# Will this change to a Trainium2 kernel pass its check?

The kernel runs 4 model parts in a row (lintf, samvit, mingru, tinystar) on the 8 cores of one Trainium2 chip. It is written with Tile and Bass and kept as a source tree under src/, which a build step joins into one file. The check builds it, runs it in the instruction-level simulator with the race detector on, and compares the outputs with a reference. The source before the change passes.

## The change

~~~diff
--- a/src/schedule.py
+++ b/src/schedule.py
@@ -58,7 +58,7 @@
             warm.spin(p, 0, 10)
             rows = exchange.swap(p, "rows", t("l.pair")[:, 0, :], t("l.pair")[:, 1, :], y)
             p.stream.through("s.far", after=rows.here)
-        with p.section("samvit"):
+        with p.section("samvit_mingru_tinystar"):
             s_attend.ahead(p)
             s_attend.prepare(p)
             qk, v = s_attend.stage(p, side)
@@ -71,9 +71,8 @@
             exchange.to_first(p, "y0", [(p.gathered["y0"], t("l.pair")[:, 1, :])], None)
             halves = exchange.scatter(p, "halves", t("s.halves"), t("s.part"), part, "R (m S j) c -> S (R m j) c", m=4, j=4)
             p.stream.through("m.gate", after=halves.here)
-        with p.section("mingru_tinystar"):
             p.act.engine.preload_act_table(FN.Silu)
-            piece, y1 = m_windows.stage(p, None)
+            piece, y1 = m_windows.stage(p, halves.there)
             pieces = exchange.gather(p, "pieces", t("m.pieces"), t("m.piece").rearrange("p k r -> p (k r)"), piece)
             p.stream.through("m.wo", after=pieces.here)
             ready = ahead(p)
~~~

## Review

Nothing has been printed yet except the change, which merges the section mingru_tinystar into samvit and passes halves.there to m_windows.stage. How does src/schedule.py order the sections, the exchanges and the stream around the changed lines?

~~~text
$ cat -n src/schedule.py | sed -n '1,80p'
1	from contextlib import ExitStack
2	from src.common import consts, exchange, outputs, slots, warm
3	from src.common.isa import ALU, FN
4	from src.common.program import Program
5	from src.lintf import attend as l_attend
6	from src.lintf import loads as l_loads
7	from src.lintf import mix as l_mix
8	from src.lintf import mlp as l_mlp
9	from src.lintf import plan as l_plan
10	from src.mingru import loads as m_loads
11	from src.mingru import mlp as m_mlp
12	from src.mingru import plan as m_plan
13	from src.mingru import scan as m_scan
14	from src.mingru import windows as m_windows
15	from src.samvit import attend as s_attend
16	from src.samvit import loads as s_loads
17	from src.samvit import mlp as s_mlp
18	from src.samvit import plan as s_plan
19	from src.samvit import scores as s_scores
20	from src.tinystar import attend as t_attend
21	from src.tinystar import keys as t_keys
22	from src.tinystar import loads as t_loads
23	from src.tinystar import mlp as t_mlp
24	from src.tinystar import plan as t_plan
25	from src.tinystar import query as t_query
26	from src.tinystar import total as t_total
27	PLAN = [*consts.PLAN, *slots.PLAN, *l_plan.PLAN, *s_plan.PLAN, *m_plan.PLAN, *t_plan.PLAN]
28	def fill(p, core):
29	    first, second = s_loads.batches(p, core)
30	    m_own, m_late = m_loads.batches(p)
31	    vec, kn, vn, t_first, t_late = t_loads.batches(p, core)
32	    small, gates, wo = m_own[:1], m_own[1:4], m_own[4:]
33	    gate, up, down = m_late
34	    for batches in (first, second, gates, [kn], small, [vec], [gate, up], wo, [down], t_first, [vn], t_late):
35	        p.stream.add(batches)
36	def ahead(p):
37	    ready = m_scan.ahead(p)
38	    t_query.ahead(p)
39	    p.dve.tensor_scalar(p.t("t.eighth"), p.t("t.rows")[0:2, :], 0.125, None, ALU.mult)
40	    return ready
41	def run(tc, ins, outs):
42	    with ExitStack() as stack, tc.manual_schedule():
43	        p = Program(tc, ins, outs, PLAN, stack)
44	        t, nc = p.t, p.nc
45	        p.stream.add(l_loads.batches(p))
46	        side = nc.vector.snap(nc.vector.partition_id() // 4)
47	        p.gathered = slots.gathered(p)
48	        with p.section("lintf"):
49	            p.stream.through("l.rows2")
50	            core = nc.sync.partition_id()
51	            fill(p, core)
52	            consts.make(p)
53	            nc.gpsimd.remote_dma_hostgen_rebase()
54	            k, mine = l_attend.stage(p)
55	            states = exchange.gather(p, "states", t("l.states"), t("l.mine").rearrange("p j f -> p (j f)"), mine)
56	            p.stream.through("s.rows", after=states.here)
57	            y = l_mlp.stage(p, l_mix.stage(p, k, states))
58	            warm.spin(p, 0, 10)
59	            rows = exchange.swap(p, "rows", t("l.pair")[:, 0, :], t("l.pair")[:, 1, :], y)
60	            p.stream.through("s.far", after=rows.here)
61	        with p.section("samvit"):
62	            s_attend.ahead(p)
63	            s_attend.prepare(p)
64	            qk, v = s_attend.stage(p, side)
65	            m_windows.prepare(p)
66	            mT = s_scores.stage(p, qk, v)
67	            heads = exchange.swap(p, "heads", t("s.other"), t("s.mT").rearrange("p j r -> p (j r)"), mT)
68	            p.stream.through("s.down1", after=heads.here)
69	            s_mlp.early(p, mT)
70	            part = s_mlp.stage(p, heads)
71	            exchange.to_first(p, "y0", [(p.gathered["y0"], t("l.pair")[:, 1, :])], None)
72	            halves = exchange.scatter(p, "halves", t("s.halves"), t("s.part"), part, "R (m S j) c -> S (R m j) c", m=4, j=4)
73	            p.stream.through("m.gate", after=halves.here)
74	        with p.section("mingru_tinystar"):
75	            p.act.engine.preload_act_table(FN.Silu)
76	            piece, y1 = m_windows.stage(p, None)
77	            pieces = exchange.gather(p, "pieces", t("m.pieces"), t("m.piece").rearrange("p k r -> p (k r)"), piece)
78	            p.stream.through("m.wo", after=pieces.here)
79	            ready = ahead(p)
80	            t_keys.turn(p, range(0, 12), (4, 5, 6, 7), t_keys.double(p))
~~~

Lines 61 and 74 open the two sections that the diff makes one, and line 76 holds the None that it replaces by halves.there. What does p.section do at entry and exit, above all in ordering?

~~~text
$ cat -n src/common/program.py | sed -n '1,80p'
1	from contextlib import contextmanager
2	from src.common.arena import Arena
3	from src.common.lanes import EPOCH, Lane
4	from src.common.stream import Stream
5	class Bank:
6	    def __init__(self, ap):
7	        self.ap, self.free = ap, None
8	class Program:
9	    def __init__(self, tc, ins, outs, plan, stack):
10	        self.tc, self.nc = tc, tc.nc
11	        nc = tc.nc
12	        self.ins = {k: v[tuple(slice(None) for _ in v.shape)] for k, v in ins.items()}
13	        self.outs = [v[:, :] for v in outs]
14	        engines = dict(pe=nc.tensor, act=nc.scalar, dve=nc.vector, pool=nc.gpsimd)
15	        self.lanes = {k: Lane(k, e, tc.alloc_semaphore("lane_" + k)) for k, e in engines.items()}
16	        self.pe, self.act, self.dve, self.pool = (self.lanes[k] for k in engines)
17	        self.arena = Arena(tc, plan, stack)
18	        self.pairs = self.arena.pairs
19	        self.bank = [Bank(self.pairs[i // 2][:, i % 2, :]) for i in range(8)]
20	        self.stream = Stream(self)
21	        self.entered = False
22	    def t(self, name):
23	        return self.arena.ap(name)
24	    @contextmanager
25	    def section(self, name):
26	        done = {}
27	        EPOCH[0] += 1
28	        with self.tc.tile_critical(name=name, done=done):
29	            for lane in self.lanes.values():
30	                lane.begin()
31	            for bank in self.bank:
32	                bank.free = None
33	            self.stream.begin()
34	            self.foreign = []
35	            yield
36	            self.stream.finish(done)
37	            for sem, count, ap in self.foreign:
38	                done.setdefault((sem, count), []).append(whole(ap))
39	            for lane in self.lanes.values():
40	                assert lane.covered, f"{name}: the last instructions of {lane.name} raise nothing"
41	                if lane.count:
42	                    done.setdefault((lane.sem, lane.count), []).extend(whole(a) for a in lane.touched.values())
43	def whole(ap):
44	    t = ap.tensor
45	    return t[tuple(slice(None) for _ in t.shape)]
~~~

The diff changes the second argument of m_windows.stage from None to halves.there, and the schedule lines do not show its use. What does m_windows.stage do with that argument, and which tiles does it read and write on which engines?

~~~text
$ cat -n src/mingru/windows.py | sed -n '1,80p'
1	from src.common.isa import ALU, FN
2	from src.common.mm import chain
3	from src.common.turn import bf16, turn
4	from src.common.vectors import FOUR
5	from src.mingru import config as C
6	N = C.OWN
7	def prepare(p):
8	    t, ident = p.t, p.t("ident")
9	    p.pool.tensor_tensor(t("m.fold"), ident[:, 0:64], ident[:, 64:128], ALU.add)
10	    p.pool.tensor_copy(t("m.order")[:, 0 : C.CRIT], ident[:N, C.REST : C.ROWS])
11	    p.pool.tensor_copy(t("m.order")[:, C.CRIT : C.ROWS], ident[:N, 0 : C.REST])
12	def stage(p, halves):
13	    t, fold, src = p.t, p.t("m.fold"), p.t("s.halves")
14	    low, twin, high = p.bank[0], p.bank[1], p.bank[2]
15	    a = chain(p, low.ap[:N, :], [(fold, src[:, 0:512])], [halves, low.free])
16	    b = chain(p, twin.ap[:N, :], [(fold, src[:, 0:512])], twin.free)
17	    c = chain(p, high.ap[:N, 0:256], [(fold, src[:, 512:768])], high.free)
18	    y = p.dve.after(a).tensor_copy(t("m.y1")[:, 0:512], low.ap[:N, :])
19	    total, root = t("m.total")[:, 0:1], t("m.total")[:, 1:2]
20	    s = p.act.after(b).activation(t("m.junk"), twin.ap[:N, :], FN.Square, accum_out=total)
21	    s = p.dve.after(s).tensor_scalar(root, total, 1.0 / C.WIDTH, C.EPS, ALU.mult, ALU.add)
22	    s = p.pool.after(s).tensor_tensor(root, root, t("half")[:N, :], ALU.pow)
23	    xn = p.dve.after(y, s).scalar_tensor_tensor(t("m.xn"), t("m.y1")[:, 0:512], root, t("m.ga"), ALU.mult, ALU.mult)
24	    c = p.act.after(c).copy(t("m.y1")[:, 512:768], high.ap[:N, 0:256])
25	    (m,) = turn(p, t("m.xn"), (3,), (FOUR,), xn)
26	    turned = bf16(p.bank[3])[:, 0 : 4 * N].rearrange("p (k r) -> p k r", k=4)
27	    piece = p.dve.after(m).tensor_copy(t("m.piece"), turned[:, :, 0 : C.SENT])
28	    low.free, twin.free, high.free, p.bank[3].free = y, s, c, piece
29	    return piece, c
~~~

Program.section calls stream.begin at entry and stream.finish at exit, which the merge removes between samvit and mingru_tinystar. What do begin, through and finish do in src/common/stream.py?

~~~text
$ cat -n src/common/stream.py | sed -n '1,80p'
1	from src.common.isa import F32
2	from src.common.lanes import Mark
3	RING = 32
4	IN_FLIGHT = 4_000_000
5	LARGE = 60_000
6	class Batch:
7	    def __init__(self, name, loads, queue="sync"):
8	        self.name, self.loads, self.queue = name, loads, queue
9	class Stream:
10	    def __init__(self, program):
11	        self.nc = program.nc
12	        self.ring = [program.tc.alloc_semaphore(f"load{i}") for i in range(RING)]
13	        self.order, self.issued = [], 0
14	        self.begin()
15	    def begin(self):
16	        self.count, self.live, self.done, self.flying = [0] * RING, {}, [], []
17	    def add(self, batches):
18	        self.order += batches
19	    def through(self, name, after=None):
20	        self.hold(after)
21	        while True:
22	            batch = self.order.pop(0)
23	            self.issue(batch)
24	            if batch.name == name:
25	                return
26	    def hold(self, mark):
27	        if mark is not None:
28	            self.nc.sync.wait_ge(mark.sem, mark.count)
29	    def issue(self, batch):
30	        large = size_of(batch.loads[0][0]) >= LARGE
31	        groups = [[load] for load in batch.loads] if large else [batch.loads]
32	        self.live[batch.name] = [self.load(group, getattr(self.nc, batch.queue)) for group in groups]
33	    def load(self, loads, engine):
34	        slot = self.issued % RING
35	        self.issued += 1
36	        if self.count[slot]:
37	            engine.wait_ge(self.ring[slot], self.count[slot])
38	        self.count[slot] += 16 * len(loads)
39	        mark = Mark(self.ring[slot], self.count[slot])
40	        if engine is self.nc.sync:
41	            self.make_room(sum(size_of(dst) for dst, _ in loads), mark)
42	        for dst, src in loads:
43	            engine.dma_start(out=dst, in_=src).then_inc(self.ring[slot], 16)
44	        self.done += [(mark, dst) for dst, _ in loads]
45	        return mark
46	    def make_room(self, size, mark):
47	        while self.flying and sum(n for n, _ in self.flying) + size > IN_FLIGHT:
48	            _, oldest = self.flying.pop(0)
49	            self.nc.sync.wait_ge(oldest.sem, oldest.count)
50	        self.flying.append((size, mark))
51	    def mark(self, *names):
52	        return [self.live.get(n) for n in names]
53	    def finish(self, done):
54	        for mark, ap in self.done:
55	            t = ap.tensor
56	            done.setdefault((mark.sem, mark.count), []).append(t[tuple(slice(None) for _ in t.shape)])
57	def size_of(ap):
58	    n = 4 if ap.dtype == F32 else 2
59	    for k in ap.shape:
60	        n *= k
61	    return n
~~~

A hazard: line 23 of windows.py reads m.ga without a stream mark. Which batch loads m.ga, and on which queue, in src/mingru/loads.py?

~~~text
$ cat -n src/mingru/loads.py | sed -n '1,60p'
1	from src.common.stream import Batch
2	from src.common.vectors import pieces, tall_loads, tiled
3	from src.mingru import config as C
4	def batches(p):
5	    i, t = (lambda n: p.ins["mingru_" + n]), p.t
6	    plain = lambda name, src: Batch("m." + name, pieces(t("m." + name), i(src).rearrange("(k p) n -> p k n", p=128), 0, i(src).shape[0] // 128, 4))
7	    split = lambda name, src: Batch("m." + name, pieces(t("m." + name), tiled(i(src)), 0, 4, 1))
8	    w = lambda name, src: Batch("m." + name, [(t("m." + name), tiled(i(src)))])
9	    row = lambda n: i(n).rearrange("(a n) -> a n", a=1)
10	    small = Batch("m.vec", tall_loads([i("b_u"), i("b_f")], t("m.vec")) + [
11	        (t("m.rows"), row("b_o")),
12	        (t("m.ga"), row("g_a").to_broadcast([C.OWN, C.WIDTH])),
13	        (t("m.gm"), row("g_m").to_broadcast([C.ROWS, C.WIDTH])),
14	    ])
15	    own = [small, w("wf", "w_f"), w("wu", "w_u"), w("wy", "w_y"), plain("wo", "w_o")]
16	    return own, [split("gate", "w_mgate"), split("up", "w_mup"), plain("down", "w_mdown")]
~~~

Line 39 of schedule.py likewise reads t.rows on DVE without a mark of its own. Which batch of src/tinystar/loads.py loads t.rows, and on which queue?

~~~text
$ cat -n src/tinystar/loads.py | sed -n '1,60p'
1	import numpy as np
2	from concourse import bass
3	from src.common.stream import Batch
4	from src.common.vectors import tall_loads, tiled, wide_loads
5	from src.tinystar import config as C
6	def cache(p, core, name, tile):
7	    src = p.ins[f"tinystar_{name}_past"].rearrange("(m s j) o n e -> m s j (o n) e", m=3, s=8)
8	    loads = []
9	    for m in range(3):
10	        mine = src[m, bass.ds(core, 1), :, :, :].rearrange("s j n e -> (s j) n e")
11	        rows = slice(4 * m, 4 * m + 4)
12	        for part, first, deep in ((tile[0:64, rows, :, :], 0, 6), (tile[64:128, rows, 0:5, :], 384, 5)):
13	            keys = mine[:, first : first + 64 * deep, :].rearrange("j (p t) e -> p j t e", t=deep)
14	            loads.append((part, keys))
15	    return loads
16	def selection():
17	    out = np.zeros((8, 12, 96), np.float32)
18	    for r in range(8):
19	        for i in range(12):
20	            out[r, i, 32 * (i // 4) + 4 * r + i % 4] = 1
21	    return out
22	def batches(p, core):
23	    i, t = (lambda n: p.ins["tinystar_" + n]), p.t
24	    split = lambda tile, src: list(zip((tile[:, 0:4], tile[:, 4:6]), tiled(i(src), joined=True)))
25	    plain = lambda name, src: Batch("t." + name, [(t("t." + name), i(src).rearrange("(k p) n -> p k n", p=128))])
26	    row = lambda n: i(n).rearrange("(a n) -> a n", a=1)
27	    table = p.nc.inline_tensor(selection(), name="row_selection")
28	    own = [
29	        Batch("t.vec", wide_loads([i(n) for n in C.WIDE], t("t.wide")) + tall_loads([i(n) for n in C.TALL], t("t.tall")) + wide_loads([i("b_up")], t("t.bias")) + [
30	            (t("t.rows")[0:1, :], row("b_o")),
31	            (t("t.rows")[1:2, :], row("b_down")),
32	            (t("t.rows")[2:3, 0:64], row("b_k")),
33	            (t("t.rows")[2:3, 64:128], row("b_k")),
34	            (t("t.rows")[3:4, 0:64], row("b_v")),
35	            (t("t.pick"), table[bass.ds(core, 1), :, :].rearrange("a i n -> (a i) n")),
36	        ]),
37	        Batch("t.kn", cache(p, core, "k", t("t.kn"))),
38	        Batch("t.vn", cache(p, core, "v", t("t.vn"))),
39	    ]
40	    first = [Batch("t.wq", split(t("t.wq"), "w_q")), Batch("t.wk", split(t("t.wk")[:, :, 0, :], "w_k")), Batch("t.wv", split(t("t.wv"), "w_v"))]
41	    return *own, first, [plain("wo", "w_o"), Batch("t.up", [(t("t.up"), tiled(i("w_up")))]), Batch("t.down", [(t("t.down"), tiled(i("w_down")))])]
~~~

The loads files show m.ga in batch m.vec and t.rows in batch t.vec. Stream.mark returns marks by batch name, and windows.py asks for none. In which lines of src/ does a stream.mark for m.vec or t.vec occur?

~~~text
$ grep -rnE 'mark\(.*"[mt]\.vec"|\.live|m\.ga|m\.vec' src
src/tinystar/query.py:11:    columns(p, t("t.cols"), parts, 3, p.stream.mark("t.vec"), p.act)
src/tinystar/query.py:14:    pool.after(p.stream.mark("t.vec")).tensor_copy(t("t.sel"), t("t.pick"))
src/schedule.py:73:            p.stream.through("m.gate", after=halves.here)
src/common/stream.py:16:        self.count, self.live, self.done, self.flying = [0] * RING, {}, [], []
src/common/stream.py:32:        self.live[batch.name] = [self.load(group, getattr(self.nc, batch.queue)) for group in groups]
src/common/stream.py:52:        return [self.live.get(n) for n in names]
src/mingru/windows.py:23:    xn = p.dve.after(y, s).scalar_tensor_tensor(t("m.xn"), t("m.y1")[:, 0:512], root, t("m.ga"), ALU.mult, ALU.mult)
src/mingru/mlp.py:35:        for b, w in ((gb, t("m.gate")), (ub, t("m.up"))):
src/mingru/mlp.py:38:                m = chain(p, p.bank[b].ap[:, n * rows : n * rows + rows], [(w[:, k, j * 128 : j * 128 + 128], t("m.h2T")[:, k, :]) for k in range(4)], [h2, p.stream.mark("m.gate", "m.up"), p.bank[b].free])
src/mingru/plan.py:6:        ("m.vec", (2, 128), BF16),
src/mingru/plan.py:9:        ("m.ga", (64, 512), BF16),
src/mingru/plan.py:21:        ("m.gate", (128, 4, 1536), BF16),
src/mingru/loads.py:10:    small = Batch("m.vec", tall_loads([i("b_u"), i("b_f")], t("m.vec")) + [
src/mingru/loads.py:12:        (t("m.ga"), row("g_a").to_broadcast([C.OWN, C.WIDTH])),
src/mingru/scan.py:7:    m = columns(p, t("m.cols")[:, 0:2], [(t("m.vec"), [slice(0, 128)])], 2, p.stream.mark("m.vec"), p.act)
~~~

Line 70 of schedule.py takes part from samvit's mlp stage, and line 72 scatters it as halves. What do the engines wait on in samvit's mlp stage, up to part, and is any wait on the m.vec load among them?

~~~text
$ cat -n src/samvit/mlp.py | sed -n '1,70p'
1	from src.common.gelu import up_gelu
2	from src.common.isa import ALU, FN
3	from src.common.mm import bias_row, chain
4	from src.common.norm import centred_halves, statistics
5	from src.common.turn import bf16, scaled, turn
6	from src.common.vectors import SIX
7	from src.common.warm import spin
8	from src.samvit import config as C
9	RESIDUAL, PARTIAL = 1, 2
10	def halves(p, pair):
11	    return [p.pairs[pair][:, 0, :], p.pairs[pair][:, 1, 0:256]]
12	def early(p, mT):
13	    t, x = p.t, p.t("s.x").rearrange("p a f -> p (a f)")
14	    for c, out in enumerate(halves(p, RESIDUAL)):
15	        cols = C.COLS[c]
16	        steps = [(t("ident"), x[:, C.CHUNKS[c]]), bias_row(p, t("s.rows"), C.ROW_O, cols, 128)]
17	        steps += [(t("s.mT")[:, k, :], t("s.own")[:, k, cols], mT) for k in range(3)]
18	        chain(p, out, steps, [p.bank[2].free, p.bank[3].free], part="first")
19	def projected(p, heads):
20	    t = p.t
21	    other = t("s.other").rearrange("p (k r) -> p k r", k=3)
22	    for c, out in enumerate(halves(p, RESIDUAL)):
23	        x1 = chain(p, out, [(other[:, k, :], t("s.far")[:, k, C.COLS[c]]) for k in range(3)], [heads.there, p.stream.mark("s.far")], part="next")
24	    return x1
25	def norm(p, x1):
26	    t, cols = p.t, p.t("s.cols")
27	    row = p.pairs[RESIDUAL][:, :, :].rearrange("p a f -> p (a f)")[:, 0:768]
28	    root = statistics(p, row, C.COLS, t("stat"), t("mean"), t("root")[:, 0:1], C.EPS, x1)
29	    xn = centred_halves(p, t("s.xn"), p.pairs[RESIDUAL][:, :, :], t("mean"), t("root")[:, 0:1], t("root")[:, 1:2], root)
30	    turned = turn(p, t("s.xn"), (6, 0), (SIX[4:6], SIX[0:4]), xn)
31	    marks = []
32	    for lane, bank, m0, tiles in ((p.dve, 0, turned[1], range(0, 4)), (p.act, 6, turned[0], range(4, 6))):
33	        for n, k in enumerate(tiles):
34	            m = scaled(p, lane, t("s.h2T")[:, k, :], bf16(p.bank[bank])[:, n * 128 : n * 128 + 128],
35	                       C.column(cols, C.TILES_M, k, C.GAIN_M), C.column(cols, C.TILES_M, k, C.BIAS_M), m0)
36	        p.bank[bank].free = m
37	        marks.append(m)
38	    xh = p.act.after(xn).activation(t("s.xh"), row, FN.Copy, scale=0.5)
39	    return marks, xh
40	def stage(p, heads):
41	    t = p.t
42	    p.act.engine.preload_act_table(FN.Gelu_apprx_tanh)
43	    x1 = projected(p, heads)
44	    spin(p, 4, 6)
45	    h2, xh = norm(p, x1)
46	    p.stream.through("t.vec", after=h2[0])
47	    hid = up_gelu(p, t("s.hid"), t("s.h2T"), t("s.up"), t("s.cols"), C.BIAS_UP, (0, 1, 6, 7), h2, [p.stream.mark("s.up0", "s.up1", "s.up2")] * 3)
48	    for c, out in enumerate(halves(p, PARTIAL)):
49	        steps = [bias_row(p, t("s.half"), C.ROW_DOWN, C.COLS[c], 128)]
50	        steps += [(t("s.hid")[:, j, :], t("s.down")[:, j, C.COLS[c]], hid[j], p.stream.mark(f"s.down{j // 6}")) for j in range(12)]
51	        m = chain(p, out, steps, p.bank[4 + c].free)
52	        m = p.dve.after(m, xh).tensor_tensor(t("s.part")[:, C.COLS[c]], out, t("s.xh")[:, C.COLS[c]], ALU.add)
53	    return m
~~~

Lines 46 of samvit/mlp.py and 12 of mingru/loads.py put the m.ga load in samvit, and no printed wait orders it before windows.py line 23; line 39 of schedule.py is like it for t.rows. The lines of src/ read so far do not show what a tile_critical orders inside itself. Which pages of docs/ describe tile_critical, its done map and the race detector?

~~~text
$ grep -rnE 'tile_critical|race detector|fresh=|manual_schedule' docs
(library or docs, not printed)
~~~

The grep pointed to docs/trainium-docs/programming-models/02-tile.md, lines 118 to 140, which say that Tile makes no instruction of a critical section's body wait for another one of that body. What does the page say of done entries?

~~~text
$ cat -n docs/trainium-docs/programming-models/02-tile.md | sed -n '114,168p'
(library or docs, not printed)
~~~

The page says that with done= Tile holds back later code that relies on what the body did with a listed tile until the value listed for that tile is reached; stream.finish had listed the tiles of m.vec. Does any line of src/ put a stream mark on DVE, Pool or ACT before windows.py line 23?

~~~text
$ grep -rnE '(dve|pool|act|lane)\.after\(.*(mark\(|ready)|lane = .*after|def columns|def up_gelu|add_dep|wait_ge|tc\.' src
src/tinystar/query.py:14:    pool.after(p.stream.mark("t.vec")).tensor_copy(t("t.sel"), t("t.pick"))
src/tinystar/query.py:27:        lane = p.pe.after(mark, p.bank[bank].free)
src/tinystar/query.py:38:    p.doubled = p.dve.after(p.stream.mark("t.wk")).tensor_copy(t("t.wk")[:, :, 1, :], t("t.wk")[:, :, 0, :])
src/tinystar/query.py:72:            lane = p.pe.after(v, p.bank[bank].free)
src/tinystar/query.py:81:    p.bank[bank].free = p.dve.after(m, p.stream.mark("t.vn")).tensor_copy(dst, src)
src/tinystar/attend.py:14:            lane = p.pe.after(q, k, p.bank[2 + 2 * g].free, p.bank[3 + 2 * g].free)
src/tinystar/attend.py:30:        lane = p.pe.after(m, bank.free)
src/tinystar/attend.py:41:            lane = p.pe.after(m, p.stream.mark("t.vn"), v if j == 5 else None, p.bank[MIX].free)
src/tinystar/attend.py:52:        lane = p.pe.after(d, bank.free)
src/tinystar/residual.py:14:            lane = p.pe.after(bank.free)
src/tinystar/keys.py:8:            lane = p.pe.after(ready, bank.free)
src/samvit/scores.py:9:        lane = p.pe.after(qk)
src/samvit/scores.py:31:        lane = p.pe.after(marks[j], bank.free)
src/samvit/scores.py:50:            lane = p.pe.after(turned[par], v, p.bank[MIX].free)
src/schedule.py:42:    with ExitStack() as stack, tc.manual_schedule():
src/schedule.py:100:        with tc.If(core == 0):
src/common/mm.py:4:        lane = p.pe.after(ready, marks)
src/common/turn.py:11:            lane = p.pe.after(ready, p.bank[b].free)
src/common/norm.py:6:        m = dve.after(ready).bn_stats(stat[:rows, i, :], part)
src/common/norm.py:22:    m = p.act.after(ready).activation(junk, x, FN.Square, accum_out=total[:rows, :])
src/common/warm.py:6:        lane = p.pe.after(after, p.bank[bank].free)
src/common/arena.py:37:        nc = self.nc = tc.nc
src/common/stream.py:12:        self.ring = [program.tc.alloc_semaphore(f"load{i}") for i in range(RING)]
src/common/stream.py:28:            self.nc.sync.wait_ge(mark.sem, mark.count)
src/common/stream.py:37:            engine.wait_ge(self.ring[slot], self.count[slot])
src/common/stream.py:49:            self.nc.sync.wait_ge(oldest.sem, oldest.count)
src/common/lanes.py:22:                self.engine.wait_ge(m.sem, m.count)
src/common/vectors.py:26:def columns(p, cols, parts, bank, ready, lane):
src/common/gelu.py:4:def up_gelu(p, hid, xT, w, cols, bias, ring, ready, landed, per_bank=PER_BANK, plain=False):
src/common/gelu.py:14:                lane = p.pe.after(ready, landed[g // per_bank], bank.free)
src/common/thin.py:5:            lane = p.pe.after(ready, marks, None if onto else bank.free)
src/common/thin.py:12:        lane = p.pe.after(mark)
src/common/exchange.py:11:    return [p.tc.alloc_semaphore(f"{name}_{end}", fresh=True) for end in ("in", "out")]
src/common/exchange.py:38:        pool.wait_ge(ready.sem, ready.count)
src/common/exchange.py:50:            pool.wait_ge(m.sem, m.count)
src/common/program.py:10:        self.tc, self.nc = tc, tc.nc
src/common/program.py:11:        nc = tc.nc
src/common/program.py:15:        self.lanes = {k: Lane(k, e, tc.alloc_semaphore("lane_" + k)) for k, e in engines.items()}
src/common/program.py:28:        with self.tc.tile_critical(name=name, done=done):
src/mingru/scan.py:16:    a = p.act.after(mf, columns_ready).activation(th, f, FN.Tanh, bias=cols[:, 2:3], scale=0.5)
(42 lines in all)
~~~

Still open is whether columns in src/common/vectors.py, reached with p.act, waits on its marks on DVE as well, which would order the t.rows read of schedule.py line 39. On which engine does columns wait?

~~~text
$ cat -n src/common/vectors.py | sed -n '1,60p'
1	from src.common.isa import BF16
2	def every(step, k, start=0):
3	    return slice(start + k, start + 128 * step, step)
4	FOUR = [every(4, k) for k in range(4)]
5	SIX = [every(6, k) for k in range(6)]
6	JOINED = FOUR + [every(2, k, 512) for k in range(2)]
7	REPEATED = FOUR + [every(2, k) for k in range(2)]
8	def hidden(tiles):
9	    return [every(tiles, k) for k in range(tiles)]
10	def tiled(src, joined=False):
11	    if joined:
12	        return [src[0:512, :].rearrange("(p k) n -> p k n", k=4), src[512:768, :].rearrange("(p k) n -> p k n", k=2)]
13	    return src.rearrange("(p k) n -> p k n", p=128)
14	def pieces(tile, src, first, last, step):
15	    return [(tile[:, k : k + step, :], src[:, k : k + step, :]) for k in range(first, last, step)]
16	def wide_loads(vectors, stack):
17	    return [(stack[i : i + 1, : v.shape[0]], v.rearrange("(a n) -> a n", a=1)) for i, v in enumerate(vectors)]
18	def tall_loads(vectors, stack):
19	    loads, at = [], 0
20	    for v in vectors:
21	        n = v.shape[0] // 128
22	        loads.append((stack[at : at + n, :], v.rearrange("(a n) -> a n", n=128)))
23	        at += n
24	    assert at == stack.shape[0]
25	    return loads
26	def columns(p, cols, parts, bank, ready, lane):
27	    dst = p.bank[bank].ap.bitcast(BF16)
28	    at, todo = 0, [(stack, s) for stack, slices in parts for s in slices]
29	    for i, (stack, s) in enumerate(todo):
30	        rows = stack.shape[0]
31	        step = rows + rows % 2
32	        lane_ = p.pe.after(ready, p.ident_ready, p.bank[bank].free)
33	        m = (lane_ if i == len(todo) - 1 else lane_.quiet).transpose(dst[:, at : at + rows], stack[:, s], p.t("ident")[:rows, :rows])
34	        at += step
35	    src = dst[:, 0:at]
36	    out = lane.after(m).copy(cols[:, 0:at], src) if lane is p.act else lane.after(m).tensor_copy(cols[:, 0:at], src)
37	    p.bank[bank].free = out
38	    return out
~~~

Columns waits for its marks on PE (vectors.py line 32), and the list of 42 lines (40 printed) showed no stream mark on DVE before windows.py line 23. The open question left for the check: is the m.ga read against its load reported as a data race?

## Verdict

1. The change removes the boundary between samvit and mingru_tinystar and makes the fold matmul on PE wait for halves.there (windows.py line 15).
2. Batch m.vec loads m.ga (mingru/loads.py lines 10 to 14). By fill's order, samvit/mlp.py line 46 issues it on the sync queue.
3. Before: stream.finish listed that load in done, and Tile made the next section's m.ga reader wait (02-tile.md). Now load and read are in one body, and Tile adds no wait between them.
4. windows.py line 23 reads m.ga on DVE and names y and s in its after, not m.vec. Those come from the fold matmuls, hence halves.there; halves depends on part, whose printed waits name s.far, s.up and s.down, not m.vec. The m.vec mark stands later, in scan.py line 7, on PE. DMA write and DVE read are unordered: this likely fires and weighs most.
5. schedule.py line 39 reads t.rows on DVE; columns waits for t.vec on PE (vectors.py line 32), so it is likely a second race.
6. Ring counts continue rising, and ring reuse waits first (stream.py line 37). No cycle was seen. An unwritten read is the less likely outcome.

Forecast: data race.

## The check

~~~text
tile_stack_lintf_samvit_mingru_tinystar.py: 46 modules, 1580 lines
E   concourse.bass_interp.WorkerRaceCondition: Worker process crashed during simulation: 1 (exit code 1), 2 (exit code 1), 3 (exit code 1), 4 (exit code 1), 5 (exit code 1), 7 (exit code 1), 8 (exit code 1)
E   Worker 1 raised bass_rust.RaceCondition: Single-core race (core 0)
E   READ(timed_kernel/m.ga_142) without proper synchronization with prior op WRITE(timed_kernel/m.ga_142) that updates load17 to 176, but this READ only waited on load17 >= 112. The prior op is SDMA packets on HWDGE queue of SP (qSPDynamicHW) engines 0,1,2,3,4,5,6,7,8,9,10,11,12,13,14,15 (#61 on engine 0).
E   Prior Instruction I-1708 :  SP DMACopy out=[dt.bfloat16@timed_kernel/m.ga_142_set:[[512, 64], [1, 512]]] in=[dt.bfloat16@mingru_g_a_set:[[0, 64], [1, 512]]] queue=qSPDynamicHW mode=Copy oob_is_err=True cce_op=AluOpType.bypass single_packet=False ant_dge_precooked=False  update:S[load17]+=16 layer=timed_kernel
E   Current Instruction I-2332 : DVE TensorScalarPtr wait:S[load2]>=48 out=[dt.bfloat16@timed_kernel/m.xn_2331_set:[[512, 64], [1, 512]]] in=[dt.bfloat16@timed_kernel/m.y1_2319_set:[[768, 64], [1, 512]], dt.float32@timed_kernel/m.total_2321_set+1:[[2, 64], [1, 1]], dt.bfloat16@timed_kernel/m.ga_142_set:[[512, 64], [1, 512]]] op0=AluOpType.mult reverse0=False op1=AluOpType.mult reverse1=False apply_transpose=False is_tensor_scalar_addr=False is_scalar_tensor_tensor=True is_tensor_tensor_scan=False negate_second_output=False  update:S[lane_dve]++1 layer=timed_kernel
E   Prior WRITE AP: PhysicalAccessPattern(ap=[[512, 64], [1, 512]], offset=0, dtype=dt.bfloat16, dynamic_ap_info=None, memref='timed_kernel/m.ga_142', memsetref='timed_kernel/m.ga_142_set', shape_register=None, bass_ap=None)
E   Current READ AP: PhysicalAccessPattern(ap=[[512, 64], [1, 512]], offset=0, dtype=dt.bfloat16, dynamic_ap_info=None, memref='timed_kernel/m.ga_142', memsetref='timed_kernel/m.ga_142_set', shape_register=None, bass_ap=None)
E   Shadow view of prior WRITE:814
E   Shadow view of current READ:814
E   Prior Instruction Traceback:
E     File "test_sim_stack_lintf_samvit_mingru_tinystar.py", line 1161, in test_tile_stack_lintf_samvit_mingru_tinystar
E       _rtest()
E     File "test_sim_stack_lintf_samvit_mingru_tinystar.py", line 867, in test_tile_stack_lintf_samvit_mingru_tinystar
E       _ret = tile_stack_lintf_samvit_mingru_tinystar_kernel(tc, ins, outs)
E     File "src/main.py:16, in tile_stack_lintf_samvit_mingru_tinystar_kernel
E       schedule__run(tc, ins, outs)
E     File "src/schedule.py:70, in schedule__run
E       part = samvit_mlp__stage(p, heads)
E     File "src/samvit/mlp.py:46, in samvit_mlp__stage
E       p.stream.through("t.vec", after=h2[0])
E     File "src/common/stream.py:23, in through
E       self.issue(batch)
E     File "src/common/stream.py:32, in issue
E       self.live[batch.name] = [self.load(group, getattr(self.nc, batch.queue)) for group in groups]
E     File "src/common/stream.py:43, in load
E       engine.dma_start(out=dst, in_=src).then_inc(self.ring[slot], 16)
E   Current Instruction Traceback:
E     File "test_sim_stack_lintf_samvit_mingru_tinystar.py", line 1161, in test_tile_stack_lintf_samvit_mingru_tinystar
E       _rtest()
E     File "test_sim_stack_lintf_samvit_mingru_tinystar.py", line 867, in test_tile_stack_lintf_samvit_mingru_tinystar
E       _ret = tile_stack_lintf_samvit_mingru_tinystar_kernel(tc, ins, outs)
E     File "src/main.py:16, in tile_stack_lintf_samvit_mingru_tinystar_kernel
E       schedule__run(tc, ins, outs)
E     File "src/schedule.py:75, in schedule__run
E       piece, y1 = mingru_windows__stage(p, halves.there)
E     File "src/mingru/windows.py:23, in mingru_windows__stage
E       xn = p.dve.after(y, s).scalar_tensor_tensor(t("m.xn"), t("m.y1")[:, 0:512], root, t("m.ga"), common_isa__ALU.mult, common_isa__ALU.mult)
E     File "src/common/lanes.py:38, in <lambda>
E       return lambda *args, **how: self.issue(op, True, args, how)
E     File "src/common/lanes.py:30, in issue
E       inst = getattr(self.engine, op)(*args, **how)
E   caused by RuntimeError: in instruction I-2332: OpDebugInfo(OpDebugInfoData { op_name: None, tensorizer_id: None, filename: Some("tile_stack_lintf_samvit_mingru_tinystar.py"), lineno: Some(94), bass_funcname: Some("common_lanes__Lane.issue"), kernel_name: Some("test_tile_stack_lintf_samvit_mingru_tinystar:timed_kernel"), 
E   (The other workers' errors are in this exception's `raised`, and on stderr.)
1 failed
~~~

## Finding the cause

The check reports a race: the DVE read of m.ga had waited on load17 only up to 112, while the load brings it to 176. The same lack may hold for t.kn, read by the keys stage. What does src/tinystar/keys.py read, on which engines and after which marks?

~~~text
$ cat -n src/tinystar/keys.py | sed -n '1,40p'
1	from src.common.turn import bf16
2	def turn(p, seqs, banks, ready=None):
3	    t = p.t
4	    for n, b in enumerate(seqs):
5	        bank = p.bank[banks[n % len(banks)]]
6	        dst = bf16(bank)[:, 0:384]
7	        for i in range(3):
8	            lane = p.pe.after(ready, bank.free)
9	            src = t("t.kn")[:, b, 2 * i : 2 * i + 2, :].rearrange("p j e -> p (j e)")
10	            m = (lane if i == 2 else lane.quiet).transpose(dst[:, i * 128 : i * 128 + 128], src, t("ident"))
11	        out = t("t.kT")[:, b, :, :].rearrange("p i n -> p (i n)")
12	        bank.free = p.dve.after(m).tensor_copy(out, dst) if n % 2 else p.act.after(m).copy(out, dst)
13	def double(p):
14	    t = p.t
15	    return p.dve.tensor_copy(t("t.kn")[64:128, :, 5, :], t("t.kn")[0:64, :, 5, :])
~~~

Beside m.ga and t.rows, a third load issued in samvit is t.kn, which keys.py reads in lines 9 and 15. Which lines of src/ name t.kn, t.vn, t.rows, t.pick, t.bias or t.eighth?

~~~text
$ grep -rnE '"t\.(kn|vn|rows|pick|bias|eighth|tall|wide)"' src
src/tinystar/query.py:10:    parts = [(t("t.wide"), JOINED), (t("t.wide"), SIX), (t("t.tall"), [slice(0, 128)]), (t("t.bias"), hidden(3))]
src/tinystar/query.py:14:    pool.after(p.stream.mark("t.vec")).tensor_copy(t("t.sel"), t("t.pick"))
src/tinystar/query.py:59:    k = chain(p, kb.ap[:, 0:B], cols_by(t("t.hT"), wk, slice(0, 128)) + [bias_col(p, t("t.rows"), C.ROW_K, slice(0, 128), B)], [hT, p.doubled])
src/tinystar/query.py:64:    steps = rows_by(t("t.hT"), t("t.wv"), slice(0, 64)) + [bias_row(p, t("t.rows"), C.ROW_V, slice(0, 64), B)]
src/tinystar/query.py:80:    dst = p.t("t.vn")[64:65, seqs[0] : seqs[-1] + 1, 5, :]
src/tinystar/query.py:81:    p.bank[bank].free = p.dve.after(m, p.stream.mark("t.vn")).tensor_copy(dst, src)
src/tinystar/mlp.py:31:        steps = [(t("t.sel"), t("t.x1")[:, C.COLS[c]]), bias_row(p, t("t.eighth"), C.ROW_DOWN, C.COLS[c], C.TOTAL)] + [(t("t.hid")[:, j, :], t("t.down")[:, j, C.COLS[c]], hid[j], p.stream.mark("t.down")) for j in range(3)]
src/tinystar/plan.py:6:        ("t.wide", (4, 768), BF16),
src/tinystar/plan.py:8:        ("t.tall", (6, 128), BF16),
src/tinystar/plan.py:13:        ("t.bias", (1, 384), BF16),
src/tinystar/plan.py:14:        ("t.rows", (4, 768), BF16),
src/tinystar/plan.py:15:        ("t.eighth", (2, 768), BF16),
src/tinystar/plan.py:16:        ("t.pick", (12, 96), F32),
src/tinystar/plan.py:19:        ("t.kn", (128, 12, 6, 64), BF16),
src/tinystar/plan.py:20:        ("t.vn", (128, 12, 6, 64), BF16),
src/tinystar/loads.py:29:        Batch("t.vec", wide_loads([i(n) for n in C.WIDE], t("t.wide")) + tall_loads([i(n) for n in C.TALL], t("t.tall")) + wide_loads([i("b_up")], t("t.bias")) + [
src/tinystar/loads.py:30:            (t("t.rows")[0:1, :], row("b_o")),
src/tinystar/loads.py:31:            (t("t.rows")[1:2, :], row("b_down")),
src/tinystar/loads.py:32:            (t("t.rows")[2:3, 0:64], row("b_k")),
src/tinystar/loads.py:33:            (t("t.rows")[2:3, 64:128], row("b_k")),
src/tinystar/loads.py:34:            (t("t.rows")[3:4, 0:64], row("b_v")),
src/tinystar/loads.py:35:            (t("t.pick"), table[bass.ds(core, 1), :, :].rearrange("a i n -> (a i) n")),
src/tinystar/loads.py:37:        Batch("t.kn", cache(p, core, "k", t("t.kn"))),
src/tinystar/loads.py:38:        Batch("t.vn", cache(p, core, "v", t("t.vn"))),
src/tinystar/attend.py:41:            lane = p.pe.after(m, p.stream.mark("t.vn"), v if j == 5 else None, p.bank[MIX].free)
src/tinystar/attend.py:43:            r = (lane if last else lane.quiet).matmul(out[rows, :], t("t.prT")[:n, g, j, rows], t("t.vn")[:n, b, j, :], start=j == 0, stop=j == 5)
src/tinystar/residual.py:12:        bias = bias_col(p, t("t.rows"), C.ROW_O, slice(j * 128, j * 128 + 128), B)
src/tinystar/keys.py:9:            src = t("t.kn")[:, b, 2 * i : 2 * i + 2, :].rearrange("p j e -> p (j e)")
src/tinystar/keys.py:15:    return p.dve.tensor_copy(t("t.kn")[64:128, :, 5, :], t("t.kn")[0:64, :, 5, :])
src/schedule.py:39:    p.dve.tensor_scalar(p.t("t.eighth"), p.t("t.rows")[0:2, :], 0.125, None, ALU.mult)
src/schedule.py:88:            p.stream.through("t.vn")
~~~

What does chain in src/common/mm.py do with its marks?

~~~text
$ cat -n src/common/mm.py | sed -n '1,20p'
1	def chain(p, out, steps, ready=None, part=None):
2	    for i, (a, b, *marks) in enumerate(steps):
3	        last = i == len(steps) - 1
4	        lane = p.pe.after(ready, marks)
5	        m = (lane if last else lane.quiet).matmul(out, a, b, start=part != "next" and i == 0, stop=last, skip_group_check=part is not None)
6	    return m
7	def rows_by(xT, w, cols):
8	    return [(xT[:, k, :], w[:, k, cols]) for k in range(xT.shape[1])]
9	def cols_by(xT, w, cols):
10	    return [(w[:, k, cols], xT[:, k, :]) for k in range(xT.shape[1])]
11	def bias_row(p, stack, i, cols, rows):
12	    n = i + 1
13	    return (p.t("ident")[:n, i : i + 1].to_broadcast([n, rows]), stack[:n, cols])
14	def bias_col(p, stack, i, cols, rows):
15	    n = i + 1
16	    return (stack[:n, cols], p.t("ident")[:n, i : i + 1].to_broadcast([n, rows]))
~~~

Does docs/ name a rule for local semaphores or for a source overwritten?

~~~text
$ grep -rnE 'local_sem.*(race|overwrit|source|read)|source.*local_sem|may be overwritten|overwrite.*(src|source)' docs
(nothing)
~~~

The lines showed keys.py line 15 reading t.kn on DVE without a mark, and chain handing its marks to after; the grep of docs/ matched nothing. The question for this run: do waits on m.vec, t.vec and t.kn ahead of these DVE reads cure the race, and does any other unordered access remain?

The message names the DVE read of m.ga at src/mingru/windows.py line 23 against the sync-queue load issued at src/samvit/mlp.py line 46. That load brings load17 to 176, and the read had waited on load17 only up to 112. Deleting the section line of mingru_tinystar put load and read into one tile_critical, where Tile adds no wait between them; before, stream.finish listed the load in done and the reader in the next section waited for it. The marks named in the read's after are y and s. Further DVE reads lost the same cover, among them t.rows at src/schedule.py line 39 in the original numbering (batch t.vec) and t.kn in double, src/tinystar/keys.py line 15. The marks of all three batches now exist in the merged section, so lane.after can wait for them.

~~~diff
--- a/src/mingru/windows.py
+++ b/src/mingru/windows.py
@@ -20,7 +20,7 @@
     s = p.act.after(b).activation(t("m.junk"), twin.ap[:N, :], FN.Square, accum_out=total)
     s = p.dve.after(s).tensor_scalar(root, total, 1.0 / C.WIDTH, C.EPS, ALU.mult, ALU.add)
     s = p.pool.after(s).tensor_tensor(root, root, t("half")[:N, :], ALU.pow)
-    xn = p.dve.after(y, s).scalar_tensor_tensor(t("m.xn"), t("m.y1")[:, 0:512], root, t("m.ga"), ALU.mult, ALU.mult)
+    xn = p.dve.after(y, s, p.stream.mark("m.vec")).scalar_tensor_tensor(t("m.xn"), t("m.y1")[:, 0:512], root, t("m.ga"), ALU.mult, ALU.mult)
     c = p.act.after(c).copy(t("m.y1")[:, 512:768], high.ap[:N, 0:256])
     (m,) = turn(p, t("m.xn"), (3,), (FOUR,), xn)
     turned = bf16(p.bank[3])[:, 0 : 4 * N].rearrange("p (k r) -> p k r", k=4)
--- a/src/schedule.py
+++ b/src/schedule.py
@@ -36,7 +36,7 @@
 def ahead(p):
     ready = m_scan.ahead(p)
     t_query.ahead(p)
-    p.dve.tensor_scalar(p.t("t.eighth"), p.t("t.rows")[0:2, :], 0.125, None, ALU.mult)
+    p.dve.after(p.stream.mark("t.vec")).tensor_scalar(p.t("t.eighth"), p.t("t.rows")[0:2, :], 0.125, None, ALU.mult)
     return ready
 def run(tc, ins, outs):
     with ExitStack() as stack, tc.manual_schedule():
--- a/src/tinystar/keys.py
+++ b/src/tinystar/keys.py
@@ -12,5 +12,5 @@
         bank.free = p.dve.after(m).tensor_copy(out, dst) if n % 2 else p.act.after(m).copy(out, dst)
 def double(p):
     t = p.t
-    return p.dve.tensor_copy(t("t.kn")[64:128, :, 5, :], t("t.kn")[0:64, :, 5, :])
+    return p.dve.after(p.stream.mark("t.kn")).tensor_copy(t("t.kn")[64:128, :, 5, :], t("t.kn")[0:64, :, 5, :])
 
~~~

The check likely passes: the three DVE reads wait for their loads, and PE reads t.kn only after the mark of double. The remaining risk is an unordered access over bytes shared by s and m tiles, likely ordered through halves.there and the s.down loads that follow heads.here.

~~~text
tile_stack_lintf_samvit_mingru_tinystar.py: 46 modules, 1580 lines
Relative error of output 0 in the simulator: 2.730e-03
Relative error of output 1 in the simulator: 4.127e-03
Relative error of output 2 in the simulator: 5.169e-03
Relative error of output 3 in the simulator: 6.181e-03
1 passed
~~~

The fix was run again with one part left out at a time (lines of the changed kernel):
- src/mingru/windows.py:23: needed; without it: E   concourse.bass_interp.WorkerRaceCondition: Worker process crashed during simulation: 1 (exit code 1), 2 (exit code 1), 3 (exit code 1), 4 (exit code 1), 5 (exit code 1), 6 (exit code 1), 8 (exit c
- src/schedule.py:39: needed; without it: E   concourse.bass_interp.WorkerRaceCondition: Worker process crashed during simulation: 1 (exit code 1), 2 (exit code 1), 3 (exit code 1), 4 (exit code 1), 5 (exit code 1), 7 (exit code 1), 8 (exit c
- src/tinystar/keys.py:15: not needed, the check passes without it.

What is left of the fix, which passes:

~~~diff
--- a/src/mingru/windows.py
+++ b/src/mingru/windows.py
@@ -20,7 +20,7 @@
     s = p.act.after(b).activation(t("m.junk"), twin.ap[:N, :], FN.Square, accum_out=total)
     s = p.dve.after(s).tensor_scalar(root, total, 1.0 / C.WIDTH, C.EPS, ALU.mult, ALU.add)
     s = p.pool.after(s).tensor_tensor(root, root, t("half")[:N, :], ALU.pow)
-    xn = p.dve.after(y, s).scalar_tensor_tensor(t("m.xn"), t("m.y1")[:, 0:512], root, t("m.ga"), ALU.mult, ALU.mult)
+    xn = p.dve.after(y, s, p.stream.mark("m.vec")).scalar_tensor_tensor(t("m.xn"), t("m.y1")[:, 0:512], root, t("m.ga"), ALU.mult, ALU.mult)
     c = p.act.after(c).copy(t("m.y1")[:, 512:768], high.ap[:N, 0:256])
     (m,) = turn(p, t("m.xn"), (3,), (FOUR,), xn)
     turned = bf16(p.bank[3])[:, 0 : 4 * N].rearrange("p (k r) -> p k r", k=4)
--- a/src/schedule.py
+++ b/src/schedule.py
@@ -36,7 +36,7 @@
 def ahead(p):
     ready = m_scan.ahead(p)
     t_query.ahead(p)
-    p.dve.tensor_scalar(p.t("t.eighth"), p.t("t.rows")[0:2, :], 0.125, None, ALU.mult)
+    p.dve.after(p.stream.mark("t.vec")).tensor_scalar(p.t("t.eighth"), p.t("t.rows")[0:2, :], 0.125, None, ALU.mult)
     return ready
 def run(tc, ins, outs):
     with ExitStack() as stack, tc.manual_schedule():
~~~

## Why

The change put the m.ga load (batch m.vec, src/samvit/mlp.py line 46) and its DVE read (src/mingru/windows.py line 23) into one section. Within a tile_critical body Tile makes no instruction wait for another one of that body (02-tile.md), and the read named y and s in its after, not m.vec. The run raised RaceCondition: the load brings load17 to 176, and the read had waited on it only up to 112. With waits on m.vec and t.vec the check passed. Leaving either out of the three-wait fix brought back WorkerRaceCondition, in excerpts that name no tile. The t.kn wait was not needed; the runs do not isolate why.

In the versions that passed, a section boundary or a wait on the batch's mark stood between the loads of m.ga and t.rows and their DVE reads; m.ga raced with neither.

Read before the verdict: src/schedule.py:1-80, src/common/program.py:1-80, src/mingru/windows.py:1-80, src/common/stream.py:1-80, src/mingru/loads.py:1-60, src/tinystar/loads.py:1-60, src/samvit/mlp.py:1-70, docs/trainium-docs/programming-models/02-tile.md:114-168, src/common/vectors.py:1-60.
